# Will this change to a Trainium2 kernel pass its check?

The kernel runs 3 model parts in a row (ditl, santa, persimmon) on the 8 cores of one Trainium2 chip. It is written with Tile and Bass and kept as a source tree under src/, which a build step joins into one file. The check builds it, runs it in the instruction-level simulator with the race detector on, and compares the outputs with a reference. The source before the change passes.

## The change

~~~diff
--- a/src/common/stream.py
+++ b/src/common/stream.py
@@ -1,17 +1,35 @@
+from contextlib import contextmanager
 from concourse import mybir
 DEPTH = 12
+PACE = 3
+CHUNK = 2
 class Stream:
     def __init__(self, env):
         self.env, self.turn, self.gate = env, 0, None
+        self.pace = [env.tc.alloc_semaphore(f"pace{i}") for i in range(PACE)]
         self.sems = [env.tc.alloc_semaphore(f"load{i}") for i in range(DEPTH)]
     def wait_for(self, name):
         self.gate = name
     def load(self, tile, *parts, engine=None):
-        env, sem = self.env, self.sems[self.turn % DEPTH]
+        sem = self.sems[self.turn % DEPTH]
+        with self._section(tile, {(sem, 16 * len(parts)): [tile[:]]}):
+            for out, source in parts:
+                (engine or self.env.nc.sync).dma_start(out=out, in_=source).then_inc(sem, 16)
+    def paced(self, tile, source):
+        queue, cuts = self.env.nc.sync, [slice(k, k + CHUNK) for k in range(0, tile.shape[1], CHUNK)]
+        counts = {sem: 16 * len(cuts[i::PACE]) for i, sem in enumerate(self.pace)}
+        with self._section(tile, {(sem, n): [tile[:]] for sem, n in counts.items()}):
+            for i, k in enumerate(cuts):
+                sem, before = self.pace[i % PACE], 16 * (i // PACE)
+                if before:
+                    queue.wait_ge(sem, before)
+                queue.dma_start(out=tile[:, k, :], in_=source[:, k, :]).then_inc(sem, 16)
+    @contextmanager
+    def _section(self, tile, done):
+        env = self.env
         self.turn += 1
-        with env.tc.tile_critical(name=f"load{self.turn}", done={(sem, 16 * len(parts)): [tile[:]]}) as section:
-            for out, source in parts:
-                (engine or env.nc.sync).dma_start(out=out, in_=source).then_inc(sem, 16)
+        with env.tc.tile_critical(name=f"load{self.turn}", done=done) as section:
+            yield
         if self.gate is not None:
             wait = mybir.DependencyInfo(mybir.DependencyClass.Sync, mybir.DependencyReason.DATA)
             env.tc.add_manual_dep(section, self.gate, wait, reason="a load held back for an exchange")
--- a/src/ditl/run.py
+++ b/src/ditl/run.py
@@ -75,7 +75,7 @@
 def attention(p, name):
     if name == "a":
         p.env.traffic.go_on()
-        held = {2: ("d.attn.a",), 3: ("d.attn.b",)}
+        held = {1: ("d.attn.a",), 2: ("d.attn.b",), 3: ("d.h.a",)}
         p.env.loom.chain("fold.q", fold.queries(p.env, p.s_columns, held), after=("d.begun", 6), eager=2.0)
     p.env.loom.until("d.attn.a" if name == "a" else "d.attn")
 def output(p, name):
@@ -103,7 +103,7 @@
         loom.until("d.out.c", "d.up.a", "fold.kv")
 def plan_mlp(p):
     env, loom, wide = p.env, p.env.loom, p.roles["wide"]
-    for i in range(4):
+    for i in (0, 1):
         s_load.output_weight(env, i)
     for name in "bc":
         loom.later(f"d.up.{name}", d_mlp.up(env, wide, p.plain if name == "b" else p.line, p.d[name]), after=(f"d.h.{name}", 8))
--- a/src/santa/attend.py
+++ b/src/santa/attend.py
@@ -9,7 +9,7 @@
 def begin(env, loom, roles, slots, pool, g):
     q, k, names = lambda: env[f"s_q_{g.name}"], lambda: env["s_k"], marks(g)
     v = lambda kt: env[f"s_kv_in_{GROUPS[kt // 3].name}"][:, kt % 3, 1, :]
-    before = ["d.fin.b", *marks(GROUPS[0]), "s.half.a"] if g.name == "b" else ["d.fin.a"]
+    before = ["d.fin.b", *marks(GROUPS[0]), "s.product.a"] if g.name == "b" else ["d.fin.a"]
     roles = roles | {"scores": roles[f"scores_{g.name}"]}
     for i, name in enumerate(names):
         at, t = divmod(i, HALVES)
--- a/src/santa/load.py
+++ b/src/santa/load.py
@@ -10,5 +10,5 @@
 def weight(env, name):
     env.stream.columns(env.take(f"s_{name}"), _by_k(env, name))
 def output_weight(env, i):
-    env.stream.columns(env.take(f"s_w_o{i}"), _by_k(env, "w_o")[:, :, 512 * i : 512 * i + 512])
+    env.stream.paced(env.take(f"s_w_o{i}"), _by_k(env, "w_o")[:, :, 512 * i : 512 * i + 512])
 
--- a/src/santa/out.py
+++ b/src/santa/out.py
@@ -15,8 +15,6 @@
         for m in range(first, first + 8):
             pair = lambda k: (env[f"s_w_o{m // 4}"][:, k, m % 4 * P : (m % 4 + 1) * P], mixed[:, k, :])
             yield from accumulating(env, ps[:, m - first, :], K, pair, g.own)
-        if first == 0:
-            yield f"s.half.{g.name}"
         out = x[:, first : first + 8, :]
         env.loom.side("dve", 1.1)
         env.nc.vector.tensor_add(rounded[:, first : first + 8, :], ps[:], out)
--- a/src/santa/plan.py
+++ b/src/santa/plan.py
@@ -10,7 +10,7 @@
     ("s_wq_own0", (P, 512), BF16, "d.attn.a", "d.attn.b", 152864),
     ("s_wq_own1", (P, 512), BF16, "d.attn.a", "d.attn.b", 149792),
     ("s_wq_own2", (P, 512), BF16, "d.attn.a", "d.attn.b", 180352),
-    ("s_wq_own3", (P, 512), BF16, "d.attn.a", "d.out.b", 162272),
+    ("s_wq_own3", (P, 512), BF16, "d.attn.a", "d.out.c", 162272),
     ("s_bq_own", (P, 2), F32, "d.out.a", "d.out.c", 194880),
     ("s_bq", (P, 8, 2), F32, "d.attn.a", "d.fin.b", 194816),
     ("s_wq0", (P, 8, 512), BF16, "d.attn.a", "d.fin.b", 49152),
@@ -22,8 +22,8 @@
     ("s_bias", (P, 2), F32, "d.out.b", "d.fin.b", 82176),
     ("s_w_o0", (P, 16, 512), BF16, "d.attn.a", "s.attn.b", 0),
     ("s_w_o1", (P, 16, 512), BF16, "d.attn.a", "s.attn.b", 16384),
-    ("s_w_o2", (P, 16, 512), BF16, "d.down.a", "s.attn.b", 32768),
-    ("s_w_o3", (P, 16, 512), BF16, "d.down.a", "s.attn.b", 154112),
+    ("s_w_o2", (P, 16, 512), BF16, "d.fin.b", "s.attn.b", 32768),
+    ("s_w_o3", (P, 16, 512), BF16, "d.fin.b", "s.attn.b", 154112),
     ("s_w_up", (P, 16, 1024), BF16, "s.out.a", "s.up.b", 121344),
     ("s_w_down", (P, 8, 2048), BF16, "s.up.a", "p.out", 0),
     ("s_k", (P, 768), BF16, "d.fin.a", "s.out.a", 179872),
--- a/src/santa/run.py
+++ b/src/santa/run.py
@@ -18,6 +18,10 @@
 def _enter(p, name):
     env, pool, s, banks = p.env, p.pool, p.s[name], p.roles["chain" if name == "a" else "spare"]
     yield from d_mlp.finish(env, banks, pool, p.d[name])
+    if name == "b":
+        env.stream.wait_for(env.live["d_finished_b"])
+        for i in (2, 3):
+            s_load.output_weight(env, i)
     yield from project.normalize(env, banks, pool, s)
     if name == "a":
         yield ("fold.kv", 0)
~~~

## Review

The diff moves the starts of s_w_o2, s_w_o3 and the end of s_wq_own3 in src/santa/plan.py, adds paced loads on three shared semaphores, and replaces the mark s.half.a. Which tiles in this plan share bytes with 32768, 154112 and 162272, and between which marks are they live?

~~~text
$ cat -n src/santa/plan.py | sed -n '1,60p'
1	from src.common.arena import Region
2	from src.common.env import BF16, F32
3	from src.common.geometry import P
4	TABLE = (
5	    ("s_rows", (P, 128), BF16, "start", "start", 203360),
6	    ("s_cols", (P, 122), F32, "start", "s.up.b", 203872),
7	    ("s_vec_bf", (P, 16), BF16, "d.mod", "d.out.c", 88320),
8	    ("s_b_q", (P, 16), F32, "d.fin.a", "d.fin.b", 83392),
9	    ("s_w_q", (P, 16, 256), BF16, "d.mod", "d.attn.b", 40960),
10	    ("s_wq_own0", (P, 512), BF16, "d.attn.a", "d.attn.b", 152864),
11	    ("s_wq_own1", (P, 512), BF16, "d.attn.a", "d.attn.b", 149792),
12	    ("s_wq_own2", (P, 512), BF16, "d.attn.a", "d.attn.b", 180352),
13	    ("s_wq_own3", (P, 512), BF16, "d.attn.a", "d.out.b", 162272),
14	    ("s_bq_own", (P, 2), F32, "d.out.a", "d.out.c", 194880),
15	    ("s_bq", (P, 8, 2), F32, "d.attn.a", "d.fin.b", 194816),
16	    ("s_wq0", (P, 8, 512), BF16, "d.attn.a", "d.fin.b", 49152),
17	    ("s_wq1", (P, 8, 512), BF16, "d.attn.a", "d.fin.b", 57344),
18	    ("s_wq2", (P, 8, 512), BF16, "d.attn.a", "d.fin.b", 96768),
19	    ("s_wq3", (P, 8, 512), BF16, "d.attn.a", "d.fin.b", 104960),
20	    ("s_w_kv", (P, 16, 256), BF16, "d.mod", "d.out.c", 32768),
21	    ("s_wkv", (P, 8, 256), BF16, "d.out.b", "d.fin.b", 84224),
22	    ("s_bias", (P, 2), F32, "d.out.b", "d.fin.b", 82176),
23	    ("s_w_o0", (P, 16, 512), BF16, "d.attn.a", "s.attn.b", 0),
24	    ("s_w_o1", (P, 16, 512), BF16, "d.attn.a", "s.attn.b", 16384),
25	    ("s_w_o2", (P, 16, 512), BF16, "d.down.a", "s.attn.b", 32768),
26	    ("s_w_o3", (P, 16, 512), BF16, "d.down.a", "s.attn.b", 154112),
27	    ("s_w_up", (P, 16, 1024), BF16, "s.out.a", "s.up.b", 121344),
28	    ("s_w_down", (P, 8, 2048), BF16, "s.up.a", "p.out", 0),
29	    ("s_k", (P, 768), BF16, "d.fin.a", "s.out.a", 179872),
30	    ("s_q_a", (P, 3, 16, 16), BF16, "d.fin.a", "s.attn.a", 76288),
31	    ("s_q_b", (P, 3, 16, 16), BF16, "d.fin.b", "s.out.a", 175104),
32	    ("s_xf", (P, 16, 96), F32, "d.fin.a", "s.down.2", 195168),
33	    ("s_y", (P, 16, 96), BF16, "s.down.5", "s.down.2", 201312),
34	    ("s_kv_own_a", (48, 2, 128), BF16, "d.fin.a", "d.fin.b", 122368),
35	    ("s_kv_in_a", (P, 3, 2, 128), BF16, "d.out.b", "s.out.a", 113152),
36	    ("s_n1_a", (P, 8, 48), BF16, "d.fin.a", "d.fin.b", 129056),
37	    ("s_xr_a", (P, 16, 48), BF16, "d.fin.b", "s.attn.b", 65536),
38	    ("s_ht_a", (P, 16, 48), BF16, "s.attn.a", "s.up.a", 202080),
39	    ("s_h_a", (P, 8, 16, 48), BF16, "s.attn.a", "s.up.a", 83968),
40	    ("s_hid_a", (P, 8, 384), BF16, "s.attn.b", "p.out", 96256),
41	    ("s_yrows0", (48, 2048), BF16, "p.attn", "s.down.2", 157184),
42	    ("s_kv_own_b", (48, 2, 128), BF16, "d.fin.b", "s.out.a", 96256),
43	    ("s_kv_in_b", (P, 3, 2, 128), BF16, "d.out.b", "s.out.a", 114688),
44	    ("s_n1_b", (P, 8, 48), BF16, "d.fin.b", "s.out.a", 120320),
45	    ("s_xr_b", (P, 16, 48), BF16, "s.out.a", "s.out.b", 76288),
46	    ("s_ht_b", (P, 16, 48), BF16, "s.out.b", "s.up.b", 59392),
47	    ("s_h_b", (P, 8, 16, 48), BF16, "s.out.a", "s.up.b", 182176),
48	    ("s_hid_b", (P, 8, 384), BF16, "s.up.a", "p.qkv", 102400),
49	    ("s_yrows2", (16, 2048), BF16, "p.attn", "end", 92160),
50	    ("s_yrows1", (16, 2048), BF16, "p.attn", "end", 53248),
51	    ("s_yrows3", (16, 2048), BF16, "s.down.2", "end", 96256),
52	    ("s_part_0", (P, 8, 16, 16), BF16, "s.down.5", "p.out", 122880),
53	    ("s_part_1", (P, 8, 16, 16), BF16, "s.down.5", "s.down.2", 57344),
54	    ("s_kv_bias", (P, 2, 128), BF16, "d.fin.a", "d.fin.b", 82880),
55	    ("s_mt_a", (P, 16, 48), BF16, "d.fin.b", "s.attn.b", 172032),
56	    ("s_mt_b", (P, 16, 48), BF16, "s.attn.a", "s.attn.b", 108544),
57	    ("s_parts_0", (P, 8, 16, 16), BF16, "p.qkv", "p.attn", 46080),
58	    ("s_parts_1", (P, 8, 16, 16), BF16, "p.attn", "s.down.2", 118784),
59	    ("s_parts_2a", (P, 8, 8, 16), BF16, "p.attn", "s.down.2", 36864),
60	    ("s_parts_2b", (P, 8, 8, 16), BF16, "p.attn", "s.down.2", 106496),
~~~

In the lines shown, s_w_o2 covers 32768 to 49152, where s_w_kv and s_w_q end by d.out.c; s_w_o3 covers 154112 to 170496, and s_wq_own3 at 162272 now runs to d.out.c. Which other lines use the mark s.half, the mark s.product or the name paced?

~~~text
$ grep -rnE 's\.half|s\.product|paced|output_weight|wait_for|stream\.|s_w_o|wq_own|alloc_semaphore|held|\.live\b' src
src/ditl/first.py:9:    env.live["pid"] = pid = nc.gpsimd.partition_id()
src/ditl/first.py:39:    pick, held = env["d_pick"], []
src/ditl/first.py:47:        held.append(ps)
src/ditl/first.py:50:    for i, ps in enumerate(held):
src/ditl/mlp.py:32:    env.live[f"d_finished_{g.name}"] = modulation.add_gated(env, y[:], x, ps[:].rearrange("p (k t) -> p k t", k=K), n, 5)
src/ditl/run.py:78:        held = {2: ("d.attn.a",), 3: ("d.attn.b",)}
src/ditl/run.py:79:        p.env.loom.chain("fold.q", fold.queries(p.env, p.s_columns, held), after=("d.begun", 6), eager=2.0)
src/ditl/run.py:102:        env.stream.wait_for(probe.ins.name)
src/ditl/run.py:107:        s_load.output_weight(env, i)
src/ditl/load.py:7:        env.stream.load(x, (x[:], env.ins["ditl_x"][j * P : (j + 1) * P, :]), engine=engine)
src/ditl/load.py:14:    env.stream.columns(env.take("d_w_mod"), _by_k(env, "w_mod"), 768)
src/ditl/load.py:17:    env.stream.load(w, *((w[:, :, i, :], _by_k(env, f"w_{x}")) for i, x in enumerate("qkv")))
src/ditl/load.py:20:        env.stream.columns(env.take(f"d_{name}"), _by_k(env, name))
src/ditl/modulation.py:26:    env.live["d_mod_acc"] = acc
src/ditl/modulation.py:29:    nc.scalar.copy(cols[:], env.live["d_mod_acc"][:])
src/ditl/modulation.py:40:    env.stream.wait_for(nc.vector.tensor_copy(mod[:].rearrange("p r m -> p (r m)"), ps[:]).ins.name)
src/common/pace.py:39:        held = deadline[0] if self.at.get(deadline[0]) == (deadline[1], 0) else ""
src/common/pace.py:40:        now = [s for s in starts if starts[s] <= self.pe + 0.05 and s != held]
src/common/line.py:6:        self.filled = [env.tc.alloc_semaphore(f"{name}_filled{i}") for i in range(RING)]
src/common/line.py:7:        self.emptied = {e: [env.tc.alloc_semaphore(f"{name}_{e}{i}") for i in range(RING)] for e in ("scalar", "vector")}
src/common/stream.py:6:        self.sems = [env.tc.alloc_semaphore(f"load{i}") for i in range(DEPTH)]
src/common/stream.py:7:    def wait_for(self, name):
src/common/stream.py:17:            env.tc.add_manual_dep(section, self.gate, wait, reason="a load held back for an exchange")
src/common/consts.py:49:    own = table.rearrange("(r i) s -> r i s", i=OWN)[env.live["pid"], :, :]
src/common/env.py:25:        self.live[name] = self.arena.take(name)
src/common/env.py:26:        return self.live[name]
src/common/env.py:29:        return self.live[name]
src/common/attention.py:44:            masked, held = cfg.causal and hi == seen, [banks.next([P, hi - lo]) for _ in pair]
src/common/attention.py:45:            for u, ps in zip(pair, held):
src/common/attention.py:49:            for ps, top, part in zip(held, tops, parts):
src/common/attention.py:138:    held = []
src/common/attention.py:140:        held.append(banks.next([P, 8, n], BF16))
src/common/attention.py:143:            exchange.read(env, name, env.nc.tensor.transpose(held[-1][:, i, :], mixed[:, b + i, :], env["ident"][:n, :n]))
src/common/attention.py:144:    for b, ps in enumerate(held):
src/common/exchange.py:28:        self.env.live[name] = dst
src/common/exchange.py:45:    env.live[name] = dst
src/santa/project.py:39:    env.live[f"s_placed_{g.name}"] = placed.ins.name
src/santa/plan.py:10:    ("s_wq_own0", (P, 512), BF16, "d.attn.a", "d.attn.b", 152864),
src/santa/plan.py:11:    ("s_wq_own1", (P, 512), BF16, "d.attn.a", "d.attn.b", 149792),
src/santa/plan.py:12:    ("s_wq_own2", (P, 512), BF16, "d.attn.a", "d.attn.b", 180352),
(67 lines in all)
~~~

No line shown outside the diff yields s.half or s.product; the list was cut at 40 of 67 lines, so this is not settled. src/ditl/mlp.py line 32 stores d_finished_b from modulation.add_gated, while wait_for elsewhere takes ins.name. What do the load sections and columns in src/common/stream.py do with the gate and the queue?

~~~text
$ cat -n src/common/stream.py | sed -n '1,40p'
1	from concourse import mybir
2	DEPTH = 12
3	class Stream:
4	    def __init__(self, env):
5	        self.env, self.turn, self.gate = env, 0, None
6	        self.sems = [env.tc.alloc_semaphore(f"load{i}") for i in range(DEPTH)]
7	    def wait_for(self, name):
8	        self.gate = name
9	    def load(self, tile, *parts, engine=None):
10	        env, sem = self.env, self.sems[self.turn % DEPTH]
11	        self.turn += 1
12	        with env.tc.tile_critical(name=f"load{self.turn}", done={(sem, 16 * len(parts)): [tile[:]]}) as section:
13	            for out, source in parts:
14	                (engine or env.nc.sync).dma_start(out=out, in_=source).then_inc(sem, 16)
15	        if self.gate is not None:
16	            wait = mybir.DependencyInfo(mybir.DependencyClass.Sync, mybir.DependencyReason.DATA)
17	            env.tc.add_manual_dep(section, self.gate, wait, reason="a load held back for an exchange")
18	            self.gate = None
19	    def columns(self, tile, source, width=512, cuts=None):
20	        width = min(width, tile.shape[2])
21	        cuts = cuts or range(0, tile.shape[2], width)
22	        self.load(tile, *((tile[:, :, c : c + width], source[:, :, c : c + width]) for c in cuts))
~~~

The diff turns on the gate d_finished_b, stored by src/ditl/mlp.py line 32 from add_gated, and src/ditl/modulation.py was shown to hold gates too. What does add_gated return, a name or an instruction, and what is the gate set at line 40 of that file?

~~~text
$ cat -n src/ditl/modulation.py | sed -n '1,75p'
1	from src.common import exchange
2	from src.common.env import ACT, ALU, BF16, F32
3	from src.common.geometry import P
4	from src.ditl.config import K
5	def section(env, s):
6	    return env["d_mod"][:].rearrange("p r m -> p (r m)")[:, 8 * s : 8 * s + K]
7	def section_bf16(env, s, k):
8	    return env["d_mod_bf"][:, 8 * s + k : 8 * s + k + 1]
9	def condition(env, banks, pool):
10	    nc = env.nc
11	    cond, silu = env["d_cond"], env.take("d_silu")
12	    half = pool.tile([8, P], F32, name="half_tanh")
13	    nc.scalar.activation(half[:], cond[:], ACT.Tanh, scale=0.5)
14	    rows = pool.tile([8, P], F32, name="silu_rows")
15	    nc.vector.scalar_tensor_tensor(rows[:], half[:], 1.0, cond[:], ALU.add, ALU.mult)
16	    halved = pool.tile([8, P], BF16, name="silu_half")
17	    nc.vector.tensor_scalar(halved[:], rows[:], 0.5, None, ALU.mult)
18	    ps = banks.next([P, 8], BF16)
19	    nc.tensor.transpose(ps[:], halved[:], env["ident"][:8, :8])
20	    nc.vector.tensor_copy(silu[:], ps[:])
21	def product(env, banks):
22	    silu, acc = env["d_silu"], banks.next([P, 6])
23	    for m in range(6):
24	        for k in range(K):
25	            env.nc.tensor.matmul(acc[:, m : m + 1], lhsT=env["d_w_mod"][:, k, m * P : (m + 1) * P], rhs=silu[:, k : k + 1], start=k == 0, stop=k == K - 1)
26	    env.live["d_mod_acc"] = acc
27	def send(env, banks, pool):
28	    nc, own, cols = env.nc, env.take("d_mod_own"), pool.tile([P, 6], F32, name="mod_cols")
29	    nc.scalar.copy(cols[:], env.live["d_mod_acc"][:])
30	    ps = banks.next([6, P])
31	    nc.tensor.transpose(ps[:], cols[:], env["ident_f32"][:])
32	    def add():
33	        nc.vector.tensor_add(own[:], ps[:], env["d_b_mod"][:])
34	        exchange.gather(env, "d_mod_rows", own[:], "R m p -> S (R m) p")
35	    return add
36	def spread(env, banks):
37	    nc, gain, mod = env.nc, env.take("d_gain"), env.take("d_mod")
38	    ps = banks.next([P, 48])
39	    nc.tensor.transpose(ps[:], env["d_mod_rows"][:], env["ident_f32"][:48, :48])
40	    env.stream.wait_for(nc.vector.tensor_copy(mod[:].rearrange("p r m -> p (r m)"), ps[:]).ins.name)
41	    nc.vector.tensor_copy(env.take("d_mod_bf")[:], ps[:])
42	    for i, s in enumerate((1, 4)):
43	        nc.vector.tensor_scalar(gain[:, 8 * i : 8 * i + 8], section(env, s), 1.0, None, ALU.add)
44	def bias_through(env, banks, out, weight, m_tiles, s, biases):
45	    nc = env.nc
46	    ps = banks.next([P, m_tiles])
47	    for m in range(m_tiles):
48	        for k in range(K):
49	            nc.tensor.matmul(ps[:, m : m + 1], lhsT=weight(k, m), rhs=section_bf16(env, s, k), start=k == 0, stop=k == K - 1)
50	    return lambda: nc.vector.tensor_add(out, ps[:], biases)
51	def scale_rows(env, weight):
52	    for k in range(K):
53	        env.nc.vector.tensor_scalar(weight(k), weight(k), env["d_gain"][:, k : k + 1], None, ALU.mult)
54	def add_gated_bias(env, pool, x, n, s, biases, engine=None):
55	    engine = engine or env.nc.vector
56	    t = pool.tile([P, K], F32, name="gated_bias")
57	    engine.tensor_mul(t[:], section(env, s), biases)
58	    return engine.tensor_add(x, x, t[:].unsqueeze(2).to_broadcast([P, K, n])).ins.name
59	def add_gated(env, out, x, ps, n, s, rounded=None):
60	    nc = env.nc
61	    t = env.take("d_gated")[:, :, :n]
62	    first = nc.vector.tensor_mul(t, ps, section(env, s).unsqueeze(2).to_broadcast([P, K, n]))
63	    if rounded is not None:
64	        nc.vector.tensor_add(rounded, t, x)
65	    nc.vector.tensor_add(out, t, x)
66	    return first.ins.name
~~~

src/ditl/modulation.py lines 62 to 66 answer the type question: add_gated returns the name of its first multiply, so that gate is a name; line 40 gates on the d_mod copy. Stream line 18 clears a gate after one load. How are a critical section's done counts and semaphore reuse treated: rebased, cleared or checked?

~~~text
$ grep -rnE 'tile_critical|done=|done counts?|critical section' docs
(library or docs, not printed)
~~~

The search pointed to docs/trainium-docs/programming-models/02-tile.md lines 118 to 160; line 147 says done values are counted from the section's entry, so sections may share a semaphore. Is a bare wait_ge in such a body also counted from the entry or absolute, and what must order two sections that share one?

~~~text
$ cat -n docs/trainium-docs/programming-models/02-tile.md | sed -n '116,166p'
(library or docs, not printed)
~~~

The cited lines settle it: docs line 157 says that, for a semaphore listed in done=, the entry count is added to the body's wait_ge, and an increment waits for the previous section's count; the pace semaphores are listed, so their shared counts stay separate. Open: the mark s.product, group 3 held to d.h.a, memory near 162272. Which lines yield marks named product, half, h or out?

~~~text
$ grep -rnE 'yield \(?f?"|yield \(f|product|queries\(|s\.half|1(5[0-9]|6[0-9])[0-9]{3}\)|d\.h\.' src
src/ditl/mlp.py:17:        yield from line.product(ps, K, pair, g.cols, [w(), h()], [hid(), bias], "scalar", evacuate, f"d_h_{g.name}")
src/ditl/plan.py:13:    ("d_mod", (P, 8, 6), F32, "d.mod", "s.attn.a", 153888),
src/ditl/plan.py:21:    ("d_w_qkv", (P, 8, 3, 128), BF16, "start", "d.attn.a", 156128),
src/ditl/plan.py:22:    ("d_w_o", (P, 8, 1024), BF16, "d.mod", "d.out.c", 163968),
src/ditl/plan.py:48:    ("d_mixed_b", (48, 8, 128), BF16, "d.attn.a", "d.out.b", 154080),
src/ditl/run.py:42:            modulation.product(env, work)
src/ditl/run.py:79:        p.env.loom.chain("fold.q", fold.queries(p.env, p.s_columns, held), after=("d.begun", 6), eager=2.0)
src/ditl/run.py:94:        loom.later("d.up.a", d_mlp.up(env, roles["wide"], p.plain, p.d["a"]), after=("d.h.a", 8))
src/ditl/run.py:109:        loom.later(f"d.up.{name}", d_mlp.up(env, wide, p.plain if name == "b" else p.line, p.d[name]), after=(f"d.h.{name}", 8))
src/ditl/out.py:21:    yield f"d.h.{g.name}"
src/ditl/modulation.py:21:def product(env, banks):
src/schedule.py:22:    yield "start", lambda: ditl.load_first(p)
src/schedule.py:23:    yield "start", lambda: ditl.first_norm(p)
src/schedule.py:24:    yield "d.mod", lambda: ditl.modulate(p)
src/schedule.py:26:        yield f"d.attn.{name}", lambda: ditl.attention(p, name)
src/schedule.py:27:        yield f"d.out.{name}", lambda: ditl.output(p, name)
src/schedule.py:28:    yield "d.down.a", lambda: ditl.plan_mlp(p)
src/schedule.py:29:    yield "d.fin.a", lambda: santa.enter(p, "a")
src/schedule.py:30:    yield "d.down.b", lambda: loom.until("d.down.c", "s.kv.a")
src/schedule.py:31:    yield "d.fin.b", lambda: santa.enter(p, "b")
src/schedule.py:33:        yield f"s.attn.{name}", lambda: santa.attention(p, name)
src/schedule.py:34:        yield f"s.out.{name}", lambda: santa.output(p, name)
src/schedule.py:36:        yield f"s.up.{name}", lambda: santa.up(p, name)
src/schedule.py:37:    yield "s.down.5", lambda: santa.first_down(p)
src/schedule.py:38:    yield "p.qkv", lambda: persimmon.rows(p)
src/schedule.py:39:    yield "p.attn", lambda: persimmon.attention(p)
src/schedule.py:40:    yield "p.out", lambda: loom.until(f"s.down.{DOWN_ORDER[-1]}")
src/schedule.py:41:    yield "s.down.2", lambda: santa.last_down(p)
src/common/line.py:8:    def product(self, ps, n, pair, columns, reads, writes, engine, evacuate, arrivals=None):
src/common/line.py:25:    def product(self, ps, n, pair, columns, reads, writes, engine, evacuate, arrivals=None):
src/common/consts.py:16:    ("square_db", (P, 8, 48), BF16, "d.out.b", "d.out.b", 156128),
src/common/linear.py:15:        product = env.nc.tensor.matmul(ps, lhsT=lhsT, rhs=rhs, start=i == 0, stop=i == n - 1)
src/common/linear.py:17:            exchange.read(env, arrivals, product)
src/common/linear.py:32:            product = env.nc.tensor.matmul(ps[:, m, :], lhsT=weight(k, m), rhs=act(k), start=k == 0, stop=k == k_tiles - 1)
src/common/linear.py:34:                exchange.read(env, arrivals, product)
src/common/linear.py:39:        product = env.nc.tensor.matmul(ps[:], lhsT=env["ident"][:], rhs=recv[:, r, :], start=r == 0, stop=r == CORES - 1)
src/common/linear.py:40:        exchange.read(env, name, product)
src/common/rowwise.py:37:    yield f"{u.mark}.w"
src/santa/mlp.py:18:        yield from line.product(ps, K, pair, g.cols, [w(), h()], [hid(), bias], "scalar", evacuate, f"s_h_{g.name}")
src/santa/project.py:44:def queries(env, banks, g):
(61 lines in all)
~~~

The 40 of 61 lines shown yield no s.product mark, so that is open; src/ditl/out.py line 21 yields d.h, and src/schedule.py shows s.attn after d.fin.b. Hazards so far: unreachable marks, PE order around queries group 3 and s_w_o2, SP queue blocking. Where does src/santa/run.py start and name s.product?

~~~text
$ cat -n src/santa/run.py | sed -n '1,75p'
1	from itertools import chain
2	from src.common.env import EXP_AND_LN
3	from src.common.loom import braid
4	from src.ditl import mlp as d_mlp
5	from src.ditl.config import GROUPS as D_GROUPS
6	from src.persimmon import attend as p_attend
7	from src.persimmon import load as p_load
8	from src.persimmon import out as p_out
9	from src.persimmon import rows as p_rows
10	from src.persimmon.config import CHUNK, SEQS
11	from src.santa import attend as s_attend
12	from src.santa import fold
13	from src.santa import project
14	from src.santa import load as s_load
15	from src.santa import mlp as s_mlp
16	from src.santa import out as s_out
17	from src.santa.config import DOWN_ORDER
18	def _enter(p, name):
19	    env, pool, s, banks = p.env, p.pool, p.s[name], p.roles["chain" if name == "a" else "spare"]
20	    yield from d_mlp.finish(env, banks, pool, p.d[name])
21	    yield from project.normalize(env, banks, pool, s)
22	    if name == "a":
23	        yield ("fold.kv", 0)
24	        project.bias_diagonals(env)
25	        fold.query_bias(env, p.s_columns)
26	    yield from project.keys_and_values(env, banks, s)
27	    yield f"s.kv.{name}"
28	    project.residual(env, p.s_columns, s)
29	    yield from project.queries(env, p.roles[f"q_{name}"], s)
30	def enter(p, name):
31	    env, loom, roles = p.env, p.env.loom, p.roles
32	    if name == "a":
33	        for tile in ("s_k", "s_xf"):
34	            env.take(tile)
35	        loom.chain("d.fin.a", _enter(p, "a"), after=("d.down.a", 12))
36	        loom.until("d.down.b")
37	        return
38	    env.nc.scalar.preload_act_table_set(EXP_AND_LN)
39	    loom.chain("d.fin.b", _enter(p, "b"), after=("d.down.b", 9))
40	    loom.busy += 1
41	    _attend(p, "a", "turned")
42	    loom.chain("d.fin.c", d_mlp.finish(env, roles["spare"], p.pool, p.d["c"]), after=("d.fin.b", 0), eager=False, low=True)
43	    loom.until("d.fin.b")
44	def _attend(p, name, banks):
45	    env, loom, s = p.env, p.env.loom, p.s[name]
46	    env.take(f"s_mt_{name}")
47	    read = [f"{mark}.w" for mark in s_attend.marks(p.s["a"])] if name == "b" else []
48	    loom.chain(f"s.keys.{name}", project.place_keys(env, p.roles[banks], s, read), after=(f"s.kv.{name}", 7))
49	    s_attend.begin(env, loom, p.roles, p.scratch["s"], p.pool, s)
50	    loom.chain(f"s.out.{name}", s_out.chain(env, p.roles[f"out_{name}"], p.pool, p.s_columns, s))
51	def attention(p, name):
52	    env, loom, roles = p.env, p.env.loom, p.roles
53	    if name == "a":
54	        p.flips = chain.from_iterable(p_attend.flip_keys(env, roles["work"], c) for c in range(SEQS // CHUNK))
55	        env.traffic.go_on()
56	        _attend(p, "b", "keys_b")
57	        loom.until("s.attn.a", "s.keys.b", "d.fin.c")
58	    else:
59	        loom.busy -= 1
60	        loom.later("s.up.a", s_mlp.up(env, p.roles["wide"], p.plain, p.s["a"], p.s_columns.at["santa_b_up"][0]), after=("s.h.a", 8))
61	        loom.until("s.product.b")
62	def output(p, name):
63	    env, loom = p.env, p.env.loom
64	    if name == "a":
65	        env.stream.wait_for(env.live["s_placed_b"])
66	        s_load.weight(env, "w_up")
67	        loom.until("s.attn.b")
68	        return
69	    loom.until("s.out.a")
70	    env.stream.wait_for(env.live["s_product_b"])
71	    p_load.keys(env, range(SEQS // CHUNK))
72	    loom.until("s.out.b")
73	def up(p, name):
74	    env, loom, banks = p.env, p.env.loom, p.roles["write"]
75	    if name == "a":
~~~

Line 61 waits for s.product.b, but its yield was not shown. The diff shifts group 2 to d.attn.b and group 3 to d.h.a, while s_wq_own2 at 180352 still ends at d.attn.b in src/santa/plan.py. What does src/santa/fold.py read after each held mark, and where does it take its own tiles?

~~~text
$ cat -n src/santa/fold.py | sed -n '1,70p'
1	from src.common import exchange
2	from src.common.env import ACT, ALU
3	from src.common.geometry import P
4	from src.common.loom import ACT as ON_ACT
5	from src.common.loom import DVE as ON_DVE
6	from src.common.loom import PE, Wait
7	from src.common.loom import POOL as ON_POOL
8	from src.santa.config import HALF, K, MINE_Q, PIECES, SCALE
9	OWN = MINE_Q * P
10	TWO = HALF // PIECES * OWN
11	def vectors(env, columns):
12	    env.nc.vector.tensor_copy(env.take("s_vec_bf")[:], columns.of(env, "santa_b_a"))
13	def _raw(env, k, m):
14	    if m < MINE_Q:
15	        return env["s_w_q"][:, k, m * P : (m + 1) * P]
16	    return env["s_w_kv"][:, k, (m - MINE_Q) * P : (m - MINE_Q + 1) * P]
17	def _through(env, banks, lo, hi):
18	    ps = banks.next([P, hi - lo])
19	    for m in range(lo, hi):
20	        for k in range(K):
21	            rhs = env["s_vec_bf"][:, k : k + 1]
22	            env.nc.tensor.matmul(ps[:, m - lo : m - lo + 1], lhsT=_raw(env, k, m), rhs=rhs, start=k == 0, stop=k == K - 1)
23	    return ps
24	def query_bias_own(env, banks):
25	    own = env.take("s_bq_own")
26	    yield PE(K * MINE_Q * 0.026)
27	    ps = _through(env, banks, 0, MINE_Q)
28	    yield ON_DVE(0.2)
29	    env.nc.vector.tensor_copy(own[:], ps[:])
30	    exchange.gather(env, "s_bq", own[:], "R p f -> S p R f")
31	def _fold(env, columns, k, one, lo, hi):
32	    nc, gain, t = env.nc, columns.of(env, "santa_g_a"), env.take(f"s_foldk{k % 2}")
33	    yield ON_ACT(0.4)
34	    nc.scalar.activation(t[:], hi, ACT.Copy, scale=gain[:, k + HALF : k + HALF + 1])
35	    yield ON_DVE(0.42)
36	    nc.vector.scalar_tensor_tensor(one, lo, gain[:, k : k + 1], t[:], ALU.mult, ALU.add)
37	    yield Wait(0.2)
38	def _fold_beside(env, columns, k, one, lo, hi):
39	    pool, gain, t = env.nc.gpsimd, columns.of(env, "santa_g_a"), env.take("s_foldq")
40	    yield ON_POOL(1.7)
41	    for i, part in enumerate((lo, hi)):
42	        at = k + HALF * i
43	        pool.tensor_mul(t[:, i, :], part, gain[:, at : at + 1].to_broadcast([P, OWN]))
44	    pool.tensor_add(one, t[:, 0, :], t[:, 1, :])
45	def queries(env, columns, after):
46	    tiles = [env.take(f"s_wq_own{i}") for i in range(PIECES)]
47	    for k in range(HALF):
48	        raw, (i, at) = env["s_w_q"], divmod(k * OWN, TWO)
49	        yield from _fold_beside(env, columns, k, tiles[i][:, at : at + OWN], raw[:, k, :], raw[:, k + HALF, :])
50	        if at + OWN == TWO:
51	            for mark in after.get(i, ()):
52	                yield (mark, 0)
53	            yield ON_POOL(0.0)
54	            exchange.gather(env, f"s_wq{i}", tiles[i][:], "R p f -> S p R f")
55	def keys_and_values(env, banks, columns):
56	    out, first = env.take("s_bias"), columns.at["santa_b_k"][0]
57	    yield PE(K * 2 * 0.026)
58	    ps = _through(env, banks, MINE_Q, MINE_Q + 2)
59	    yield ON_DVE(0.2)
60	    env.nc.vector.tensor_add(out[:], ps[:], env["s_cols"][:, first : first + 2])
61	    one, raw = env.take("s_wkv"), env["s_w_kv"]
62	    for k in range(HALF):
63	        yield from _fold(env, columns, k, one[:, k, :], raw[:, k, :], raw[:, k + HALF, :])
64	def weight(env, k, m):
65	    i, at = divmod(k * OWN, TWO)
66	    return env[f"s_wq{i}"][:, m // MINE_Q, at + m % MINE_Q * P : at + (m % MINE_Q + 1) * P]
67	def query_bias(env, columns):
68	    out, apart = env.take("s_b_q"), lambda ap: ap.rearrange("p (r m) -> p r m", m=MINE_Q)
69	    env.nc.vector.tensor_add(apart(out[:]), env["s_bq"][:], apart(columns.of(env, "santa_b_q")))
70	    env.nc.vector.tensor_scalar(out[:], out[:], SCALE, None, ALU.mult)
~~~

src/santa/fold.py lines 47 to 54 answer it: the held marks stop the chain before the gather, so group 3 is folded from s_w_q, and own2 is gathered, only after d.attn.b. Both tiles end at d.attn.b in the plan. Does that mark come inside the phase d.attn.b in src/ditl/run.py, and how long can the chain lag?

~~~text
$ cat -n src/ditl/run.py | sed -n '60,118p'
60	    add = modulation.bias_through(env, work, bias[:, 0:3], lambda k, m: w[:, k, m, :], 3, 0, env["d_cols"][:, first : first + 3])
61	    next(p.columns_of_x)
62	    add()
63	    modulation.scale_rows(env, lambda k: w[:, k, :, :].rearrange("p m c -> p (m c)"))
64	    for g, m in ((a, 1), (b, 1), (a, 0), (c, 1), (c, 0)):
65	        for _ in d_attend.queries_or_keys(env, work, g, m, m == 1):
66	            pass
67	    d_attend.value_bias(env)
68	    next(p.own_x)
69	    modulation.add_gated_bias(env, pool, env["d_xf"][:], P, 2, columns.of(env, "ditl_b_o"), env.nc.gpsimd)
70	    env.take("mask_qk")
71	    consts.load_mask(env)
72	    fold.vectors(env, p.s_columns)
73	    env.loom.mark("d.begun")
74	    env.loom.later("d.attn", d_attend.attend(env, p.roles, pool, p.scratch["d"]))
75	def attention(p, name):
76	    if name == "a":
77	        p.env.traffic.go_on()
78	        held = {2: ("d.attn.a",), 3: ("d.attn.b",)}
79	        p.env.loom.chain("fold.q", fold.queries(p.env, p.s_columns, held), after=("d.begun", 6), eager=2.0)
80	    p.env.loom.until("d.attn.a" if name == "a" else "d.attn")
81	def output(p, name):
82	    env, loom, roles, columns = p.env, p.env.loom, p.roles, p.d_columns
83	    def up_bias():
84	        up_bias, w_up = columns.of(env, "ditl_b_up"), env["d_w_up"]
85	        modulation.bias_through(env, roles["chain"], env["d_bias"][:, 3:7], lambda k, m: w_up[:, k, m * P : (m + 1) * P], 4, 3, up_bias)()
86	    def chain_of(name, banks, bias=None):
87	        work = d_out.chain(env, roles[banks], p.pool, columns, p.d[name], bias)
88	        loom.chain(f"d.out.{name}", work, after=(f"d.attn.{name}", 9 if name == "a" else 7))
89	    if name == "a":
90	        loom.chain("fold.bias", fold.query_bias_own(env, roles["chain"]))
91	        chain_of("a", "chain", up_bias)
92	    if name == "b":
93	        loom.chain("fold.kv", fold.keys_and_values(env, roles["spare"], p.s_columns), eager=0.5)
94	        loom.later("d.up.a", d_mlp.up(env, roles["wide"], p.plain, p.d["a"]), after=("d.h.a", 8))
95	        chain_of("b", "four")
96	        loom.until("d.out.a")
97	        chain_of("c", "six")
98	        loom.until("d.out.b")
99	    if name == "c":
100	        loom.later("d.down.a", d_mlp.down(env, roles["wide"], p.d["a"]), after=("d.up.a", 0))
101	        probe = env.nc.gpsimd.tensor_copy(env.take("d_probe")[:], env["d_h_a"][:1, 0, 0, :1])
102	        env.stream.wait_for(probe.ins.name)
103	        loom.until("d.out.c", "d.up.a", "fold.kv")
104	def plan_mlp(p):
105	    env, loom, wide = p.env, p.env.loom, p.roles["wide"]
106	    for i in range(4):
107	        s_load.output_weight(env, i)
108	    for name in "bc":
109	        loom.later(f"d.up.{name}", d_mlp.up(env, wide, p.plain if name == "b" else p.line, p.d[name]), after=(f"d.h.{name}", 8))
110	        loom.later(f"d.down.{name}", d_mlp.down(env, wide, p.d[name]), after=(f"d.up.{name}", 0))
111	    loom.until("d.down.a")
~~~

Line 80 closes phase d.attn.b on the whole task d.attn; the lines do not show how much work follows the mark d.attn.b, so group 3 may read s_w_q (40960 to 49152), and own2 (180352 to 181376) may be gathered, after their end. Which tiles start from d.attn.b to d.down.a near those bytes, and which lines name s_foldq and s.product?

~~~text
$ grep -rnE ', "d\.(attn\.b|out\.[abc]|down\.a)", "|s_foldq|s\.product|s\.\{?product|"s_product|\(f?"s\.[a-z]+\.\{|yield f"s\.p' src
src/ditl/plan.py:40:    ("d_xr_a", (P, 8, 48), BF16, "d.out.a", "d.out.b", 138272),
src/ditl/plan.py:41:    ("d_ht_a", (P, 8, 48), BF16, "d.out.a", "d.out.b", 137504),
src/ditl/plan.py:43:    ("d_hid_a", (P, 4, 384), BF16, "d.out.b", "d.down.a", 191136),
src/ditl/plan.py:44:    ("d_part_a", (P, 8, 8, 48), BF16, "d.out.c", "d.down.a", 195168),
src/ditl/plan.py:45:    ("d_parts_a", (P, 8, 8, 48), BF16, "d.out.b", "d.down.b", 122912),
src/ditl/plan.py:49:    ("d_hid_b", (P, 4, 384), BF16, "d.down.a", "d.fin.a", 170496),
src/ditl/plan.py:50:    ("d_part_b", (P, 8, 8, 48), BF16, "d.down.a", "d.down.b", 173728),
src/ditl/plan.py:51:    ("d_parts_b", (P, 8, 8, 48), BF16, "d.out.b", "d.fin.b", 129824),
src/ditl/plan.py:54:    ("d_xr_b", (P, 8, 48), BF16, "d.out.b", "d.out.b", 81152),
src/ditl/plan.py:55:    ("d_ht_b", (P, 8, 48), BF16, "d.out.b", "d.out.c", 190368),
src/ditl/plan.py:57:    ("d_xr_c", (P, 8, 32), BF16, "d.out.b", "d.out.c", 82944),
src/ditl/plan.py:58:    ("d_ht_c", (P, 8, 32), BF16, "d.out.b", "d.out.c", 76224),
src/ditl/plan.py:59:    ("d_h_c", (P, 8, 8, 32), BF16, "d.out.b", "d.down.b", 149792),
src/ditl/plan.py:61:    ("d_hid_c", (P, 4, 256), BF16, "d.down.a", "d.down.b", 120320),
src/ditl/plan.py:62:    ("d_part_c", (P, 8, 8, 32), BF16, "d.down.a", "d.fin.b", 182176),
src/ditl/plan.py:63:    ("d_parts_c", (P, 8, 8, 32), BF16, "d.out.b", "s.attn.a", 116224),
src/ditl/plan.py:73:    ("d_probe", (1, 1), BF16, "d.out.c", "d.out.c", 180384),
src/ditl/plan.py:74:    ("d_mt_a", (P, 8, 48), BF16, "d.out.a", "d.out.b", 73728),
src/ditl/plan.py:75:    ("d_mt_b", (P, 8, 48), BF16, "d.out.b", "d.out.b", 80384),
src/ditl/plan.py:76:    ("d_mt_c", (P, 8, 32), BF16, "d.out.b", "d.out.c", 82432),
src/ditl/plan.py:77:    ("d_gated", (P, 8, 48), F32, "d.out.a", "s.attn.a", 135968),
src/schedule.py:15:    "start", "d.mod", "d.attn.a", "d.out.a", "d.attn.b", "d.out.b", "d.attn.c", "d.out.c", "d.down.a", "d.fin.a", "d.down.b",
src/schedule.py:40:    yield "p.out", lambda: loom.until(f"s.down.{DOWN_ORDER[-1]}")
src/common/consts.py:13:    ("centred_da", (P, 8, 48), F32, "d.out.a", "d.out.b", 121344),
src/common/consts.py:14:    ("square_da", (P, 8, 48), BF16, "d.out.a", "d.out.b", 129056),
src/common/consts.py:15:    ("centred_db", (P, 8, 48), F32, "d.out.b", "d.out.b", 74688),
src/common/consts.py:16:    ("square_db", (P, 8, 48), BF16, "d.out.b", "d.out.b", 156128),
src/common/consts.py:17:    ("centred_dc", (P, 8, 32), F32, "d.out.b", "d.out.c", 180608),
src/common/consts.py:18:    ("square_dc", (P, 8, 32), BF16, "d.out.b", "d.out.c", 203360),
src/santa/plan.py:14:    ("s_bq_own", (P, 2), F32, "d.out.a", "d.out.c", 194880),
src/santa/plan.py:21:    ("s_wkv", (P, 8, 256), BF16, "d.out.b", "d.fin.b", 84224),
src/santa/plan.py:22:    ("s_bias", (P, 2), F32, "d.out.b", "d.fin.b", 82176),
src/santa/plan.py:25:    ("s_w_o2", (P, 16, 512), BF16, "d.down.a", "s.attn.b", 32768),
src/santa/plan.py:26:    ("s_w_o3", (P, 16, 512), BF16, "d.down.a", "s.attn.b", 154112),
src/santa/plan.py:35:    ("s_kv_in_a", (P, 3, 2, 128), BF16, "d.out.b", "s.out.a", 113152),
src/santa/plan.py:43:    ("s_kv_in_b", (P, 3, 2, 128), BF16, "d.out.b", "s.out.a", 114688),
src/santa/plan.py:68:    ("s_foldq", (P, 2, 256), F32, "d.attn.a", "d.attn.b", 150816),
src/santa/plan.py:69:    ("s_foldk0", (P, 256), F32, "d.out.b", "d.out.c", 201312),
src/santa/plan.py:70:    ("s_foldk1", (P, 256), F32, "d.out.b", "d.out.c", 120320),
src/santa/fold.py:39:    pool, gain, t = env.nc.gpsimd, columns.of(env, "santa_g_a"), env.take("s_foldq")
(50 lines in all)
~~~

In the list, s_w_o2 covers 40960 to 49152 from d.down.a, a start that the diff moves to d.fin.b; centred_dc (180608) and d_probe (180384) overlap own2, and d_h_c (149792 to 153888) covers own1, s_foldq and own0 from d.out.b; s.product stayed unshown at 40 of 50 lines. Does src/common check phases at take, and what orders a peer's write into such bytes?

~~~text
$ grep -rnE 'assert|raise |alloc_sbuf|handshake|remote|signal|gpsimd|def (take|gather|read|go_on|phase|enter|until)|phase|self\.(now|ends?|last|live)\b|ready|issue_after' src/common
src/common/pace.py:26:    def ready(self, stage):
src/common/pace.py:38:        starts = {s: at for s in STAGES if (at := self.ready(s)) is not None}
src/common/pace.py:59:    def take(self, stage, us, start):
src/common/norm.py:16:    assert root == int(root)
src/common/arena.py:25:        assert lo <= hi and end <= SBUF_BYTES, r
src/common/arena.py:27:            assert other != r.name and not (a < end and r.at < b and x <= hi and lo <= y), f"{r.name} meets {other}"
src/common/arena.py:33:        self.when, self.now = {s: i for i, s in enumerate(stages)}, 0
src/common/arena.py:37:    def enter(self, stage):
src/common/arena.py:38:        assert self.when[stage] >= self.now, f"{stage} comes too late"
src/common/arena.py:39:        self.now = self.when[stage]
src/common/arena.py:42:        if not self.when[r.first] <= self.now <= self.when[r.last]:
src/common/arena.py:43:            stage = next(s for s, i in self.when.items() if i == self.now)
src/common/arena.py:45:    def take(self, name):
src/common/loom.py:24:    ready: float = 0.0
src/common/loom.py:36:        task.ready, task.low = self.t["pe"], low
src/common/loom.py:55:        ready = max(task.ready + slack, self.reached[mark] + us if mark else 0.0)
src/common/loom.py:56:        return max(self.t[task.step.engine if task.step else "pe"], ready)
src/common/loom.py:63:                self.reached[task.scope] = max(task.ready, self.t["pe"]) if not task.chain else task.ready
src/common/loom.py:66:                task.ready += item.us
src/common/loom.py:68:                self.reached[item] = task.ready if task.chain else self.t["pe"]
src/common/loom.py:71:                    task.ready = item.time
src/common/loom.py:81:            task.ready = self.t["pe"]
src/common/loom.py:94:        assert not force or self.tasks
src/common/loom.py:105:            task.ready = start + task.step.us + HOP
src/common/loom.py:107:    def until(self, *marks):
src/common/loom.py:110:                assert self.tasks, f"nothing reaches {mark}"
src/common/consts.py:51:        nc.gpsimd.dma_start(out=env["mask_qk"][h * OWN : (h + 1) * OWN, :], in_=own)
src/common/columns.py:9:        assert n <= P
src/common/env.py:24:    def take(self, name):
src/common/env.py:25:        self.live[name] = self.arena.take(name)
src/common/env.py:26:        return self.live[name]
src/common/env.py:29:        return self.live[name]
src/common/exchange.py:2:from concourse.kernels.custom_comms.operand import DstId, remote_transfer
src/common/exchange.py:15:    def go_on(self):
src/common/exchange.py:16:        assert not self.open
src/common/exchange.py:26:        assert name in self.open, f"{name} is sent, but open are {[*self.open]}"
src/common/exchange.py:29:        inc = self.handle.remote_dma_broadcast_einops(view(dst) if view else dst[:], src, remote_sem=arrived, sizes=sizes or None, **form)
src/common/exchange.py:43:    assert name in traffic.open, f"{name} is sent, but open are {[*traffic.open]}"
src/common/exchange.py:47:    queue = engine or env.nc.gpsimd
src/common/exchange.py:53:            remote_transfer(dst_ids=to, dma_engine_mask=sum(engines[i :: len(pieces)]), remote_sem=arrived.sem, src=src, dst=view(dst, rank))
(44 lines in all)
~~~

src/common/arena.py line 27 asserts disjoint live regions and line 42 tests the stage at take, but the consequence on line 44 was not shown; for src/common/exchange.py the lines showed the open names and the remote_sem of the sends, not what holds a peer's write back. Both points stayed open. Does the changed kernel finish its check, and with which result?

## Verdict

1. The change paces the s_w_o loads, starts s_w_o2 and s_w_o3 after d_finished_b, delays the query gathers of groups 1, 2 and 3, and moves attention b behind s.product.a.
2. Counts: eight cuts over three semaphores give 48, 48 and 32. Before, each load had its own turn among twelve semaphores. Now the pace semaphores are shared by sections that list them in done=. For a listed semaphore, by 02-tile.md line 157, Tile keeps counting until the context closes, offsets the wait_ge calls inside a section by what had been counted when it began, and holds an increment back while the section before still lacks part of its count. Closed.
3. Gate: src/ditl/modulation.py line 66 returns a name, and _enter sets the gate directly before s_w_o2. Stream line 18 clears it; s_w_o3 follows on the same queue. A cycle through SP is unlikely, but not all SP users were read.
4. Memory: s_w_o2 and s_w_o3 start later. s_wq_own3 covers 162272 to 163296, beside d_w_o at 163968; arena line 27 refuses overlaps. The list of starts was cut and omitted d.attn.c, so this is partly open.
5. Marks: s.product.b is awaited in src/santa/run.py line 61; the yield of s.product.a was not read, so it is likely present but open.
6. Heaviest risk: group 3 uses s_foldq, and own2 is sent, after d.attn.b; both end at stage d.attn.b. The stage runs until d.attn, including group c. d_h_c and centred_dc reuse the bytes, likely well after the fold. Peer ordering remains open. It likely holds.

Forecast: passes.

## The check

~~~text
tile_stack_ditl_santa_persimmon.py: 46 modules, 2336 lines
Relative error of output 0 in the simulator: 2.257e-03
Relative error of output 1 in the simulator: 4.540e-03
Relative error of output 2 in the simulator: 5.140e-03
1 passed
~~~

## What the pass rests on

The check passed with output errors of 2.257e-03, 4.540e-03 and 5.140e-03, so neither open point broke the kernel. The new completion rule of src/common/stream.py lists the tile under three pace semaphores. Which lines of src/santa/out.py read the four s_w_o tiles, and which line yields s.product?

~~~text
$ cat -n src/santa/out.py | sed -n '1,50p'
1	from src.common import exchange
2	from src.common.geometry import P
3	from src.common.linear import accumulating
4	from src.common.loom import DVE
5	from src.common.norm import column_norm
6	from src.santa.attend import marks
7	from src.santa.config import EPS, K
8	def chain(env, banks, pool, columns, g):
9	    for mark in marks(g):
10	        yield (mark, 0)
11	    yield f"s.attn.{g.name}"
12	    x, mixed, rounded = env["s_xf"][:, :, g.mine], env[f"s_mt_{g.name}"], env.take(f"s_xr_{g.name}")
13	    for first in (0, 8):
14	        ps = banks.next([P, 8, g.own])
15	        for m in range(first, first + 8):
16	            pair = lambda k: (env[f"s_w_o{m // 4}"][:, k, m % 4 * P : (m % 4 + 1) * P], mixed[:, k, :])
17	            yield from accumulating(env, ps[:, m - first, :], K, pair, g.own)
18	        out = x[:, first : first + 8, :]
19	        env.loom.side("dve", 1.1)
20	        env.nc.vector.tensor_add(rounded[:, first : first + 8, :], ps[:], out)
21	        env.live[f"s_product_{g.name}"] = env.nc.vector.tensor_add(out, ps[:], out).ins.name
22	    yield f"s.product.{g.name}"
23	    yield DVE(0.0)
24	    own = env.take(f"s_ht_{g.name}")
25	    yield from column_norm(env, banks, pool, f"s{g.name}", own[:], x, rounded[:], K, g.own, EPS, g.name == "a", columns.of(env, "santa_g_m"), columns.of(env, "santa_b_m"))
26	    exchange.gather_columns(env, f"s_h_{g.name}", own[:])
27	    yield f"s.h.{g.name}"
28	    env.nc.gpsimd.tensor_add(x, x, columns.of(env, "santa_b_down").unsqueeze(2).to_broadcast([P, K, g.own]))
~~~

The completion rule itself stands in src/common/stream.py, where the three pace keys are built. Which exact lines list the tile under each pace semaphore, and which wait_ge stands between the eight cuts?

~~~text
$ cat -n src/common/stream.py | sed -n '1,42p'
1	from contextlib import contextmanager
2	from concourse import mybir
3	DEPTH = 12
4	PACE = 3
5	CHUNK = 2
6	class Stream:
7	    def __init__(self, env):
8	        self.env, self.turn, self.gate = env, 0, None
9	        self.pace = [env.tc.alloc_semaphore(f"pace{i}") for i in range(PACE)]
10	        self.sems = [env.tc.alloc_semaphore(f"load{i}") for i in range(DEPTH)]
11	    def wait_for(self, name):
12	        self.gate = name
13	    def load(self, tile, *parts, engine=None):
14	        sem = self.sems[self.turn % DEPTH]
15	        with self._section(tile, {(sem, 16 * len(parts)): [tile[:]]}):
16	            for out, source in parts:
17	                (engine or self.env.nc.sync).dma_start(out=out, in_=source).then_inc(sem, 16)
18	    def paced(self, tile, source):
19	        queue, cuts = self.env.nc.sync, [slice(k, k + CHUNK) for k in range(0, tile.shape[1], CHUNK)]
20	        counts = {sem: 16 * len(cuts[i::PACE]) for i, sem in enumerate(self.pace)}
21	        with self._section(tile, {(sem, n): [tile[:]] for sem, n in counts.items()}):
22	            for i, k in enumerate(cuts):
23	                sem, before = self.pace[i % PACE], 16 * (i // PACE)
24	                if before:
25	                    queue.wait_ge(sem, before)
26	                queue.dma_start(out=tile[:, k, :], in_=source[:, k, :]).then_inc(sem, 16)
27	    @contextmanager
28	    def _section(self, tile, done):
29	        env = self.env
30	        self.turn += 1
31	        with env.tc.tile_critical(name=f"load{self.turn}", done=done) as section:
32	            yield
33	        if self.gate is not None:
34	            wait = mybir.DependencyInfo(mybir.DependencyClass.Sync, mybir.DependencyReason.DATA)
35	            env.tc.add_manual_dep(section, self.gate, wait, reason="a load held back for an exchange")
36	            self.gate = None
37	    def columns(self, tile, source, width=512, cuts=None):
38	        width = min(width, tile.shape[2])
39	        cuts = cuts or range(0, tile.shape[2], width)
40	        self.load(tile, *((tile[:, :, c : c + width], source[:, :, c : c + width]) for c in cuts))
~~~

src/santa/out.py line 16 shows matmul pairs reading all 16 k slices of each s_w_o tile, and line 22 yields s.product for either group. src/common/stream.py line 21 lists the tile under three pace keys. Does the kernel fail when pace1, which carries cuts 1, 4 and 7, no longer counts for the tile?

Line 21 of src/common/stream.py calls a w_o tile finished only when pace0, pace1 and pace2 have all reached their counts. The wait_ge calls order at most the cuts before the last ones: SP issues cut 7 after pace1 reached 32, when cuts 1 and 4 have ended, so of the three counts that line 21 lists for the tile only pace1's shows the end of cut 7. With an empty list under pace1 the semaphore remains listed and the counts stay right, but the readers in src/santa/out.py line 16 likely lose their order after the writes to k 8, 9, 14 and 15, which should be a data race.

~~~diff
--- a/src/common/stream.py
+++ b/src/common/stream.py
@@ -18,7 +18,7 @@
     def paced(self, tile, source):
         queue, cuts = self.env.nc.sync, [slice(k, k + CHUNK) for k in range(0, tile.shape[1], CHUNK)]
         counts = {sem: 16 * len(cuts[i::PACE]) for i, sem in enumerate(self.pace)}
-        with self._section(tile, {(sem, n): [tile[:]] for sem, n in counts.items()}):
+        with self._section(tile, {(sem, n): [] if sem is self.pace[1] else [tile[:]] for sem, n in counts.items()}):
             for i, k in enumerate(cuts):
                 sem, before = self.pace[i % PACE], 16 * (i // PACE)
                 if before:
~~~

The build likely succeeds; the run then likely stops with RaceCondition between a DMA write of cut 4 or 7 and a PE read of an s_w_o tile, likely s_w_o0.

~~~text
tile_stack_ditl_santa_persimmon.py: 46 modules, 2336 lines
E   concourse.bass_interp.WorkerRaceCondition: Worker process crashed during simulation: 3 (exit code 1), 5 (exit code 1), 7 (exit code 1), 8 (exit code 1)
E   Worker 3 raised bass_rust.RaceCondition: Single-core race (core 2)
E   READ(s_w_o0_2103) without proper synchronization with prior op WRITE(s_w_o0_2103) that updates pace1 to 48, but this READ only waited on pace1 >= 32. The prior op is SDMA packets on HWDGE queue of SP (qSPDynamicHW) engines 0,1,2,3,4,5,6,7,8,9,10,11,12,13,14,15 (#32 on engine 0).
E   Prior Instruction I-2118 :  SP DMACopy wait:S[pace1]>=32 out=[dt.bfloat16@s_w_o0_2103_set+7168:[[8192, 128], [512, 2], [1, 512]]] in=[dt.bfloat16@santa_w_o_set+3670016:[[2048, 128], [262144, 2], [1, 512]]] queue=qSPDynamicHW mode=Copy oob_is_err=True cce_op=AluOpType.bypass single_packet=False ant_dge_precooked=True  update:S[pace1]+=16 layer=timed_kernel/d.down.a
E   Current Instruction I-10019 :  PE Ldweights in=[dt.bfloat16@s_w_o0_2103_set+7168:[[8192, 128], [1, 128]]] tile_size=(128, 128) tile_position=(0, 0)  layer=timed_kernel/s.attn.a/s.out.a
E   Prior WRITE AP: PhysicalAccessPattern(ap=[[8192, 128], [512, 2], [1, 512]], offset=7168, dtype=dt.bfloat16, dynamic_ap_info=None, memref='s_w_o0_2103', memsetref='s_w_o0_2103_set', shape_register=None, bass_ap=None)
E   Current READ AP: PhysicalAccessPattern(ap=[[8192, 128], [1, 128]], offset=7168, dtype=dt.bfloat16, dynamic_ap_info=None, memref='s_w_o0_2103', memsetref='s_w_o0_2103_set', shape_register=None, bass_ap=None)
E   Shadow view of prior WRITE:1537
E   Shadow view of current READ:252
E   Prior Instruction Traceback:
E     File "test_sim_stack_ditl_santa_persimmon.py", line 1161, in test_tile_stack_ditl_santa_persimmon
E       _rtest()
E     File "test_sim_stack_ditl_santa_persimmon.py", line 867, in test_tile_stack_ditl_santa_persimmon
E       _ret = tile_stack_ditl_santa_persimmon_kernel(tc, ins, outs)
E     File "src/main.py:21, in tile_stack_ditl_santa_persimmon_kernel
E       schedule__run(env, stack)
E     File "src/schedule.py:49, in schedule__run
E       step()
E     File "src/schedule.py:28, in <lambda>
E       yield "d.down.a", lambda: ditl_run__plan_mlp(p)
E     File "src/ditl/run.py:107, in ditl_run__plan_mlp
E       santa_load__output_weight(env, i)
E     File "src/santa/load.py:13, in santa_load__output_weight
E       env.stream.paced(env.take(f"s_w_o{i}"), santa_load___by_k(env, "w_o")[:, :, 512 * i : 512 * i + 512])
E     File "src/common/stream.py:26, in paced
E       queue.dma_start(out=tile[:, k, :], in_=source[:, k, :]).then_inc(sem, 16)
E   Current Instruction Traceback:
E     File "test_sim_stack_ditl_santa_persimmon.py", line 1161, in test_tile_stack_ditl_santa_persimmon
E       _rtest()
E     File "test_sim_stack_ditl_santa_persimmon.py", line 867, in test_tile_stack_ditl_santa_persimmon
E       _ret = tile_stack_ditl_santa_persimmon_kernel(tc, ins, outs)
E     File "src/main.py:21, in tile_stack_ditl_santa_persimmon_kernel
E       schedule__run(env, stack)
E     File "src/schedule.py:49, in schedule__run
E       step()
E     File "src/schedule.py:33, in <lambda>
E       yield f"s.attn.{name}", lambda: santa_run__attention(p, name)
E     File "src/santa/run.py:61, in santa_run__attention
E       loom.until("s.attn.a", "s.keys.b", "d.fin.c")
E     File "src/common/loom.py:111, in until
...
E     File "src/common/linear.py:15, in common_linear__accumulating
E       product = env.nc.tensor.matmul(ps, lhsT=lhsT, rhs=rhs, start=i == 0, stop=i == n - 1)
E   caused by RuntimeError: in instruction I-10019: OpDebugInfo(OpDebugInfoData { op_name: None, tensorizer_id: None, filename: Some("tile_stack_ditl_santa_persimmon.py"), lineno: Some(519), bass_funcname: Some("common_linear__accumulating"), kernel_name: Some("test_tile_stack_ditl_santa_persimmon:timed_kernel/s.attn.a/s.out.a"), 
E   (The other workers' errors are in this exception's `raised`, and on stderr.)
1 failed
~~~

## Why

In src/common/stream.py, paced splits each s_w_o load into eight DMAs on the SP queue, counted by pace0, pace1 and pace2, and lists the tile under all three final counts; this version passed. With pace1's list emptied, the run stopped with RaceCondition on core 2: a PE Ldweights read s_w_o0 at offset 7168, where the last cut writes. That cut raises pace1 to 48, while the read had waited only on pace1 >= 32. This bears out the pace1 listing; the runs do not isolate the listings under pace0 and pace2, the d_finished_b gate, the held marks or the move to s.product.a.

In these runs, w_o loads whose tile was listed under counts covering all of its DMAs held; with the tile missing under the last cut's semaphore, a read of s_w_o0 raced.

Read before the verdict: src/santa/plan.py:1-60, src/common/stream.py:1-40, src/ditl/modulation.py:1-75, docs/trainium-docs/programming-models/02-tile.md:116-166, src/santa/run.py:1-75, src/santa/fold.py:1-70, src/ditl/run.py:60-118.
